# Will this change to a Trainium2 kernel pass its check?

The kernel runs 3 model parts in a row (opt, t5dec, granited) on the 8 cores of one Trainium2 chip. It is written with Tile and Bass and kept as a source tree under src/, which a build step joins into one file. The check builds it, runs it in the instruction-level simulator with the race detector on, and compares the outputs with a reference. The source before the change passes.

## The change

~~~diff
--- a/src/common/residual.py
+++ b/src/common/residual.py
@@ -3,8 +3,8 @@
 from src.common.kit import ALU, BF16, F32, G, J, KT, P, by_feature
 from src.common.project import accumulate
 from src.common.weave import Soon
-SCATTER = {"a": 7.0, "b": 9.0, "c": 10.0}
-GATHER = {"a": 9.0, "b": 13.0, "c": 14.0}
+SCATTER = {"a": 8.0, "b": 11.0, "c": 12.0}
+GATHER = {"a": 10.0, "b": 15.0, "c": 16.0}
 def send_sums(kit, grp, m, w, c=0):
     arena = kit.arena
     rows = kit.boxes.rows(grp, c)
--- a/src/common/stream.py
+++ b/src/common/stream.py
@@ -42,9 +42,6 @@
         for n in names:
             self.open += self.held.pop(n)
             del self.views[n]
-    def extend(self, offsets):
-        self.open += range(len(self.offsets), len(self.offsets) + len(offsets))
-        self.offsets = self.offsets + offsets
     def slot(self):
         k = self.open.pop(0)
         self.held.setdefault(self.name, []).append(k)
--- a/src/granited/layer.py
+++ b/src/granited/layer.py
@@ -3,7 +3,7 @@
 from src.granited import attention, cache, ffn, residual, weights
 from src.granited.config import B, HT, LAYERS
 from src.granited.consts import Consts
-GATHER = 5.5
+GATHER = 6.5
 class Granite:
     def __init__(self, kit, first_gain):
         self.kit, self.c, self.g, self.first_gain = kit, Consts(kit), weights.gains(kit), first_gain
--- a/src/layout.py
+++ b/src/layout.py
@@ -21,8 +21,6 @@
         plan[name] = [base + k * size for k in range(slots)]
         base += size * slots
     return base
-def slots(base, end):
-    return [base + 2 * SLOT * k for k in range((end - base) // (2 * SLOT))]
 def plan():
     out = {}
     boxes = stack(out, 0, CONSTS)
@@ -35,7 +33,7 @@
     tail = stack(out, later, t5.RINGS)
     end = stack(out, tail, opt.TAIL)
     assert stack(out, tail, GRANITED) <= end
-    out["w"] = slots(-(-end // 32) * 32, LIMIT)
-    out["w_more"] = slots(early, tail) + slots(source, shared)
+    weights = -(-end // 32) * 32
+    out["w"] = [weights + 2 * SLOT * k for k in range((LIMIT - weights) // (2 * SLOT))]
     return out
 
--- a/src/schedule.py
+++ b/src/schedule.py
@@ -19,7 +19,7 @@
 SENDS = 60
 E = mybir.EngineType
 BY_HAND = {E.PE, E.Activation, E.DVE, E.Pool}
-LOADS, CRITICAL, SOURCE, CHUNKS, TAIL_GROUP, KEYS, LATE = 0, 1, 9, 10, 12.5, 14, 20
+LOADS, CRITICAL, SOURCE, CHUNKS, TAIL_GROUP, KEYS, LATE = 0, 1, 9, 10, 14.5, 14, 20
 def run(tc, ins, outs):
     kit = Kit(tc, ins, outs)
     with ExitStack() as stack:
@@ -54,7 +54,9 @@
         opt_weights.plan_up(kit, 1)
         opt_weights.plan_down(kit, 1)
         t5_weights.plan_layer(kit)
+        t5_weights.plan_feed(kit, LEAD)
         granite_weights.plan(kit)
+        t5_weights.plan_feed(kit, TAIL)
     def run(self):
         kit, w = self.kit, self.kit.weaver
         kit.stream.window(4, None)
@@ -115,7 +117,6 @@
         for c in (1, 2):
             yield from collect.send(kit, CHUNK, self.late[c - 1], [(0, CHUNK.n, y0[c * P : (c + 1) * P, :], box.rows_tiles[c][:])], after)
         yield lambda: TAIL in self.t5.finished
-        kit.stream.extend(kit.arena.plan["w_more"])
         b16 = collect.rounded(kit, TAIL, self.t5.finished[TAIL], 4)
         yield from collect.send(kit, TAIL, b16, [(0, TAIL.n, y1[LEAD.total :, :], box.out_tile[LEAD.total :, :])])
 
--- a/src/t5dec/ffn.py
+++ b/src/t5dec/ffn.py
@@ -6,10 +6,12 @@
     slots = grp.slots(h)
     hid = arena.tile("t_hid", [P, HT, n], BF16, slot)
     for m in range(HT):
-        yield from kit.stream.need(f"t5gu{m}")
+        name = f"t5gu{m}{grp.name}"
+        yield from kit.stream.need(name)
         acc = arena.acc()
-        for a, w in enumerate(kit.stream.get(f"t5gu{m}")):
+        for a, w in enumerate(kit.stream.get(name)):
             feature_major(kit, grp.tokens(acc[:, a * n : (a + 1) * n]), w, 0, slots)
+        kit.stream.free(name)
         g = arena.tile("t_gate", [P, n], F32)
         nc.scalar.activation(out=g[:], in_=acc[:, :n], func=ACT.Gelu_apprx_tanh)
         nc.vector.tensor_tensor(out=hid[:, m, :], in0=g[:], in1=acc[:, n : 2 * n], op=ALU.mult)
--- a/src/t5dec/layer.py
+++ b/src/t5dec/layer.py
@@ -58,10 +58,9 @@
         self.passed("w_cq", "w_co")
         h = yield from self.normed(grp, "g_m")
         hid = yield from ffn.hidden(kit, grp, h, int(not lead))
-        self.passed(*(f"gu{m}" for m in range(HT)))
-        downs = [f"t5d{m}" for m in range(0, HT, 2)]
+        downs = [f"t5d{m}{grp.name}" for m in range(0, HT, 2)]
         yield from s.need(*downs)
         yield from self.added(grp, [hid[:, m, :] for m in range(HT)], [w for n in downs for w in s.get(n)])
-        self.passed(*(f"d{m}" for m in range(0, HT, 2)))
+        s.free(*downs)
         self.finished[grp] = self.x[grp]
 
--- a/src/t5dec/weights.py
+++ b/src/t5dec/weights.py
@@ -31,8 +31,9 @@
     s.plan("t5w_o", 1, lambda: output(kit, kit.ins["t5dec_w_o"]))
     s.plan("t5w_cq", 1, lambda: square(kit, kit.ins["t5dec_w_cq"]))
     s.plan("t5w_co", 1, lambda: output(kit, kit.ins["t5dec_w_co"]))
+def plan_feed(kit, grp):
     for m in range(HT):
-        s.plan(f"t5gu{m}", 1, lambda m=m: gate_up(kit, m))
+        kit.stream.plan(f"t5gu{m}{grp.name}", 1, lambda m=m: gate_up(kit, m))
     for m in range(0, HT, 2):
-        s.plan(f"t5d{m}", 1, lambda m=m: down(kit, m))
+        kit.stream.plan(f"t5d{m}{grp.name}", 1, lambda m=m: down(kit, m))
 
~~~

## Review

The diff drops the stream's extend, splits the T5 feed weights by group and changes the numbers in SCATTER, GATHER and TAIL_GROUP. How does src/common/stream.py, the file of the second hunk, hand out, hold and free its slots, and what orders a load into a reused slot?

~~~text
$ cat -n src/common/stream.py | sed -n '1,80p'
1	from src.common.exchange import AFTER
2	from src.common.kit import BF16, P
3	SLOT = 4096
4	RUN, RUN_LONG = 512, 1024
5	LANES = 3
6	FREELY = 1000
7	SECONDS = 3.6
8	class Stream:
9	    def __init__(self, kit):
10	        self.kit = kit
11	        self.offsets = kit.arena.plan["w"]
12	        self.open, self.held, self.views, self.due = list(range(len(self.offsets))), {}, {}, {}
13	        self.lanes = [kit.tc.alloc_semaphore(f"lane{n}") for n in range(LANES)]
14	        self.loads, self.clock, self.run, self.queue = 0, 0.0, RUN, []
15	        self.budget, self.pending, self.after = FREELY, 0, None
16	    def plan(self, name, slots, load):
17	        self.queue.append((name, slots, load))
18	    def hold(self):
19	        self.budget = 0
20	    def window(self, loads, after):
21	        self.budget, self.after = loads, after
22	    def loader(self):
23	        while self.queue:
24	            name, slots, load = self.queue.pop(0)
25	            self.pending = slots
26	            if slots:
27	                yield lambda: len(self.open) >= slots and self.budget >= slots
28	            self.budget, self.pending = self.budget - slots, 0
29	            self.name = name
30	            self.views[name] = load()
31	            self.due[name] = self.clock
32	            yield
33	    def need(self, *names):
34	        names_left = [n for n, _, _ in self.queue]
35	        last = max((names_left.index(n) + 1 for n in names if n in names_left), default=0)
36	        self.budget = max(self.budget, sum(slots for _, slots, _ in self.queue[:last]) + self.pending)
37	        yield lambda: all(n in self.views for n in names)
38	        yield max(0.0, max(self.due[n] for n in names) - self.kit.weaver.now)
39	    def get(self, name):
40	        return self.views[name]
41	    def free(self, *names):
42	        for n in names:
43	            self.open += self.held.pop(n)
44	            del self.views[n]
45	    def extend(self, offsets):
46	        self.open += range(len(self.offsets), len(self.offsets) + len(offsets))
47	        self.offsets = self.offsets + offsets
48	    def slot(self):
49	        k = self.open.pop(0)
50	        self.held.setdefault(self.name, []).append(k)
51	        return self.kit.arena.place(f"w{k}", self.offsets[k], [P, SLOT], BF16)
52	    def fill(self, tile, moves):
53	        sync = self.kit.nc.sync
54	        lane = self.lanes[self.loads % LANES]
55	        self.loads += 1
56	        self.clock = max(self.clock, self.kit.weaver.now) + SECONDS
57	        with self.kit.tc.tile_critical(name=f"load{self.loads}", done={(lane, 16 * len(moves)): [tile]}) as section:
58	            for out, src in moves:
59	                sync.dma_start(out=out, in_=src).then_inc(lane, 16)
60	        if self.after is not None:
61	            self.kit.tc.add_manual_dep(section, self.after.ins.name, AFTER, reason="loads wait for the exchange")
62	    def flat(self, src):
63	        n, tile = src.shape[1], self.slot()
64	        ways = max(1, min(2, n // self.run))
65	        runs = [t.rearrange("p (r n) -> p r n", n=n if ways == 1 else self.run) for t in (tile[:, :n], src)]
66	        self.fill(tile, [[r[:, a::ways, :] for r in runs] for a in range(ways)])
67	        return tile[:, :n]
68	    def blocks(self, src):
69	        _, a, n = src.shape
70	        tile = self.slot()
71	        view = tile[:, : a * n].rearrange("p (a n) -> p a n", n=n)
72	        self.fill(tile, [[t[:, :, at : min(at + self.run, n)] for t in (view, src)] for at in range(0, n, self.run)])
73	        return view
~~~

stream.py lines 43-51 return slots to the list and place a new tile at the same offset; line 24 takes loads in queue order, line 27 makes each wait for open slots and budget, and line 36 raises the budget for a need. From the schedule hunk: where do LEAD and TAIL stand in the queue, who calls hold and window, and how are the group priorities used?

~~~text
$ cat -n src/schedule.py | sed -n '1,80p'
1	from contextlib import ExitStack
2	from concourse import mybir
3	from src.common import collect, consts
4	from src.common.arena import Arena
5	from src.common.exchange import Exchange
6	from src.common.groups import CHUNK, LEAD, TAIL
7	from src.common.kit import TABLES, P, Kit
8	from src.common.mailbox import Mailboxes
9	from src.common.stream import FREELY, Stream
10	from src.common.vectors import ByFeature
11	from src.common.weave import Permits, Weaver
12	from src.granited import weights as granite_weights
13	from src.granited.layer import Granite
14	from src.layout import plan
15	from src.opt import weights as opt_weights
16	from src.opt.chain import Opt
17	from src.t5dec import weights as t5_weights
18	from src.t5dec.layer import Layer as T5
19	SENDS = 60
20	E = mybir.EngineType
21	BY_HAND = {E.PE, E.Activation, E.DVE, E.Pool}
22	LOADS, CRITICAL, SOURCE, CHUNKS, TAIL_GROUP, KEYS, LATE = 0, 1, 9, 10, 12.5, 14, 20
23	def run(tc, ins, outs):
24	    kit = Kit(tc, ins, outs)
25	    with ExitStack() as stack:
26	        kit.arena = Arena(kit, stack, plan())
27	        kit.boxes = Mailboxes(kit)
28	        kit.exchange = Exchange(kit, stack, kit.boxes.all, SENDS)
29	        kit.weaver, kit.stream = Weaver(kit), Stream(kit)
30	        kit.rows, kit.scores = Permits(len(kit.arena.plan["row"])), Permits(2)
31	        stack.enter_context(tc.manual_schedule(engines=BY_HAND))
32	        kit.nc.scalar.preload_act_table_set(TABLES)
33	        Program(kit).run()
34	class Program:
35	    def __init__(self, kit):
36	        self.kit = kit
37	        consts.identity(kit)
38	        self.opt = Opt(kit)
39	        self.features = ByFeature(kit, opt_weights.features(kit) | t5_weights.features(kit))
40	        self.biases = opt_weights.biases(kit)
41	        next(self.biases)
42	        consts.make(kit)
43	        self.loads()
44	    def loads(self):
45	        kit = self.kit
46	        opt_weights.plan_attention(kit, 0)
47	        t5_weights.plan_source_weights(kit)
48	        t5_weights.plan_source(kit, 0)
49	        opt_weights.plan_up(kit, 0)
50	        for q in (1, 2, 3):
51	            t5_weights.plan_source(kit, q)
52	        opt_weights.plan_down(kit, 0)
53	        opt_weights.plan_attention(kit, 1)
54	        opt_weights.plan_up(kit, 1)
55	        opt_weights.plan_down(kit, 1)
56	        t5_weights.plan_layer(kit)
57	        granite_weights.plan(kit)
58	    def run(self):
59	        kit, w = self.kit, self.kit.weaver
60	        kit.stream.window(4, None)
61	        w.add(LOADS, kit.stream.loader())
62	        w.add(CRITICAL, self.critical())
63	        w.add(SOURCE, self.prepare())
64	        for c in (1, 2):
65	            w.add(lambda c=c: CHUNKS + self.opt.stage[c], self.opt.chain(c))
66	        w.add(LATE, self.turn_vectors())
67	        w.add(LATE, self.outputs())
68	        w.run()
69	    def turn_vectors(self):
70	        self.vectors = self.features.turn()
71	        yield
72	        self.opt.take_vectors(self.vectors | next(self.biases))
73	    def prepare(self):
74	        kit = self.kit
75	        yield lambda: kit.exchange.used == 3
76	        kit.stream.window(FREELY, kit.first_arrived)
77	        consts.masks(kit)
78	        self.t5 = T5(kit, self.vectors)
79	        kit.weaver.add(LATE, self.late_constants())
80	        yield
~~~

From the schedule hunk at line 115: what do the lines around the removed extend call do, and which process issues the collective sends and their order?

~~~text
$ cat -n src/schedule.py | sed -n '81,140p'
81	        yield from self.t5.mem.task()
82	    def late_constants(self):
83	        yield 60.0
84	        self.granite = Granite(self.kit, self.vectors["granite"][:, 0, :])
85	    def critical(self):
86	        kit, opt = self.kit, self.opt
87	        yield from opt.chain(0)
88	        self.x0 = collect.rounded(kit, CHUNK, opt.result[0], 0)
89	        yield lambda: opt.done[1, "attended"] == 3
90	        t, g = self.t5, self.granite
91	        t.enter(self.x0)
92	        kit.weaver.add(TAIL_GROUP, t.task(TAIL))
93	        yield from t.task(LEAD)
94	        a16 = collect.rounded(kit, LEAD, t.finished[LEAD], 1)
95	        yield lambda: self.late is not None
96	        kit.weaver.add(KEYS, g.keys())
97	        kit.weaver.add(KEYS, self.small_rows(a16))
98	        yield from g.task(a16, kit.outs[2][:, :])
99	    def small_rows(self, a16):
100	        box = self.kit.boxes.out_tile[: LEAD.total, :]
101	        yield from collect.send(self.kit, LEAD, a16, [(0, LEAD.n, self.kit.outs[1][: LEAD.total, :], box)])
102	        yield 6.0
103	        self.granite.own(box)
104	    late = None
105	    def outputs(self):
106	        kit, opt, box = self.kit, self.opt, self.kit.boxes
107	        y0, y1 = kit.outs[0], kit.outs[1]
108	        yield lambda: len(opt.result) == 3
109	        self.late = [collect.rounded(kit, CHUNK, opt.result[c], 1 + c) for c in (1, 2)]
110	        used = kit.exchange.used
111	        yield lambda: kit.exchange.used > used + 2
112	        after = kit.exchange.arrived
113	        spans = [(0, LEAD.n, y0[: LEAD.total, :], box.full_tiles[2][: LEAD.total, :]), (LEAD.n, TAIL.n, y0[LEAD.total : P, :], box.full_tiles[2][LEAD.total :, :])]
114	        yield from collect.send(kit, CHUNK, self.x0, spans, after)
115	        for c in (1, 2):
116	            yield from collect.send(kit, CHUNK, self.late[c - 1], [(0, CHUNK.n, y0[c * P : (c + 1) * P, :], box.rows_tiles[c][:])], after)
117	        yield lambda: TAIL in self.t5.finished
118	        kit.stream.extend(kit.arena.plan["w_more"])
119	        b16 = collect.rounded(kit, TAIL, self.t5.finished[TAIL], 4)
120	        yield from collect.send(kit, TAIL, b16, [(0, TAIL.n, y1[LEAD.total :, :], box.out_tile[LEAD.total :, :])])
~~~

Schedule lines 54-57 queue the feed weights before granite, and line 92 runs TAIL beside LEAD at a priority; the diff puts TAIL feeds behind granite. From the layout hunk: who shares bytes with w and w_more, in particular the TAIL and GRANITED stacks?

~~~text
$ cat -n src/layout.py | sed -n '1,45p'
1	from src.common.consts import CONSTS
2	from src.common.mailbox import BOXES
3	from src.common.stream import SLOT
4	from src.granited.plan import RINGS as GRANITED
5	from src.opt import plan as opt
6	from src.t5dec import plan as t5
7	LIMIT = 212_700
8	KB = 1024
9	SHARED = [
10	    ("row", 4 * KB, 2),
11	    ("x_out", KB // 2, 5),
12	    ("n_sq", KB, 2),
13	    ("n_t", KB, 2),
14	    ("n_stat", 128, 8),
15	    ("n_part", 128, 4),
16	    ("a_stat", 32, 16),
17	]
18	def stack(plan, base, rings):
19	    for name, size, slots in rings:
20	        assert name not in plan and size % 32 == 0, name
21	        plan[name] = [base + k * size for k in range(slots)]
22	        base += size * slots
23	    return base
24	def slots(base, end):
25	    return [base + 2 * SLOT * k for k in range((end - base) // (2 * SLOT))]
26	def plan():
27	    out = {}
28	    boxes = stack(out, 0, CONSTS)
29	    source = stack(out, boxes, BOXES)
30	    shared = stack(out, source, t5.EARLY)
31	    early = stack(out, shared, SHARED)
32	    later = stack(out, early, opt.RINGS)
33	    assert stack(out, early, t5.ATTENTION) <= later
34	    stack(out, later, [("boot", KB // 2, 8)])
35	    tail = stack(out, later, t5.RINGS)
36	    end = stack(out, tail, opt.TAIL)
37	    assert stack(out, tail, GRANITED) <= end
38	    out["w"] = slots(-(-end // 32) * 32, LIMIT)
39	    out["w_more"] = slots(early, tail) + slots(source, shared)
40	    return out
~~~

From the stream's plan, need, free and budget: which loads are planned, and where are they freed?

~~~text
$ grep -rnE '\.plan\(|\bs\.(free|need|get)|stream\.(free|need|get|hold|window|extend)|passed|extend\(|plan_|SCATTER|GATHER' src
src/schedule.py:46:        opt_weights.plan_attention(kit, 0)
src/schedule.py:47:        t5_weights.plan_source_weights(kit)
src/schedule.py:48:        t5_weights.plan_source(kit, 0)
src/schedule.py:49:        opt_weights.plan_up(kit, 0)
src/schedule.py:51:            t5_weights.plan_source(kit, q)
src/schedule.py:52:        opt_weights.plan_down(kit, 0)
src/schedule.py:53:        opt_weights.plan_attention(kit, 1)
src/schedule.py:54:        opt_weights.plan_up(kit, 1)
src/schedule.py:55:        opt_weights.plan_down(kit, 1)
src/schedule.py:56:        t5_weights.plan_layer(kit)
src/schedule.py:57:        granite_weights.plan(kit)
src/schedule.py:60:        kit.stream.window(4, None)
src/schedule.py:76:        kit.stream.window(FREELY, kit.first_arrived)
src/schedule.py:118:        kit.stream.extend(kit.arena.plan["w_more"])
src/common/stream.py:45:    def extend(self, offsets):
src/common/residual.py:6:SCATTER = {"a": 7.0, "b": 9.0, "c": 10.0}
src/common/residual.py:7:GATHER = {"a": 9.0, "b": 13.0, "c": 14.0}
src/common/residual.py:31:    yield Soon(SCATTER[grp.name])
src/common/residual.py:37:    yield GATHER[grp.name]
src/t5dec/layer.py:26:    def passed(self, *names):
src/t5dec/layer.py:30:                self.kit.stream.free("t5" + n)
src/t5dec/layer.py:40:        yield from s.need("t5w_q", "t5w_k", "t5w_v")
src/t5dec/layer.py:42:        q = yield from self_attention.project(kit, grp, h, [s.get("t5w_" + n) for n in "qkv"], self.cache)
src/t5dec/layer.py:44:        self.passed("w_q", "w_k", "w_v")
src/t5dec/layer.py:47:        yield from s.need("t5w_o")
src/t5dec/layer.py:48:        yield from self.added(grp, mix, s.get("t5w_o"))
src/t5dec/layer.py:49:        self.passed("w_o")
src/t5dec/layer.py:52:        yield from s.need("t5w_cq")
src/t5dec/layer.py:53:        q = yield from cross_attention.queries(kit, grp, h, s.get("t5w_cq"))
src/t5dec/layer.py:56:        yield from s.need("t5w_co")
src/t5dec/layer.py:57:        yield from self.added(grp, mix, s.get("t5w_co"))
src/t5dec/layer.py:58:        self.passed("w_cq", "w_co")
src/t5dec/layer.py:61:        self.passed(*(f"gu{m}" for m in range(HT)))
src/t5dec/layer.py:63:        yield from s.need(*downs)
src/t5dec/layer.py:64:        yield from self.added(grp, [hid[:, m, :] for m in range(HT)], [w for n in downs for w in s.get(n)])
src/t5dec/layer.py:65:        self.passed(*(f"d{m}" for m in range(0, HT, 2)))
src/t5dec/memory.py:19:        wk, wv = s.get("t5w_ck"), s.get("t5w_cv")
src/t5dec/memory.py:31:        yield from s.need("t5w_ck", "t5w_cv")
src/t5dec/memory.py:33:            yield from s.need(f"t5mem{q}")
src/t5dec/memory.py:38:                yield from self.turn(s.get(f"t5mem{q}")[:, a, :], mem)
(112 lines in all)
~~~

Layout lines 38-39 show that w_more covers T5 memory which the new code never lends out, so no overlay is added; w alone must now serve. Which loads does src/granited get and free, and where does it use GATHER?

~~~text
$ grep -rnE 'plan\(|need\(|free\(|\.get\(|GATHER|exchange|RINGS|yield' src/granited
src/granited/layer.py:6:GATHER = 5.5
src/granited/layer.py:14:            yield from s.need(f"g{l}k", f"g{l}kt")
src/granited/layer.py:15:            kt = s.get(f"g{l}kt")[:].rearrange("p (b t) -> p b t", b=B)
src/granited/layer.py:16:            yield from cache.turn(self.kit, s.get(f"g{l}k"), kt)
src/granited/layer.py:17:            s.free(f"g{l}k")
src/granited/layer.py:20:        yield from self.kit.stream.need("g_block")
src/granited/layer.py:21:        self.c.blanks(self.kit.stream.get("g_block"))
src/granited/layer.py:23:        yield from self.exchange(full, x16[:], 1.0, 5)
src/granited/layer.py:25:    def exchange(self, box, mine, behind, loads):
src/granited/layer.py:27:        arrived = self.kit.exchange.gather(box, mine)
src/granited/layer.py:28:        yield GATHER + behind
src/granited/layer.py:32:        yield from self.exchange(full, self.mine[:], 0.7, loads)
src/granited/layer.py:39:        yield from s.need(f"g{l}q", f"g{l}kv")
src/granited/layer.py:41:        q, k = yield from attention.project(kit, c, xg, rstd, s.get(f"g{l}q"), s.get(f"g{l}kv"))
src/granited/layer.py:42:        s.free(f"g{l}q", f"g{l}kv")
src/granited/layer.py:43:        yield lambda: l in self.turned
src/granited/layer.py:45:        kt = s.get(f"g{l}kt")[:].rearrange("p (b t) -> p b t", b=B)
src/granited/layer.py:46:        yield kit.scores.free
src/granited/layer.py:50:        s.free(f"g{l}kt")
src/granited/layer.py:51:        yield 1.9
src/granited/layer.py:52:        yield from s.need(f"g{l}v")
src/granited/layer.py:53:        m = yield from attention.mix(kit, c, prob, s.get(f"g{l}v"))
src/granited/layer.py:54:        s.free(f"g{l}v")
src/granited/layer.py:56:        yield from self.exchange(mixes, m[:], 0.0, 1)
src/granited/layer.py:60:        yield from s.need(f"g{l}o")
src/granited/layer.py:61:        yield lambda: self.mine is not None
src/granited/layer.py:62:        self.mine = residual.add(self.kit, self.mine, s.get(f"g{l}o"), [mixes[:, k, :] for k in range(16)])
src/granited/layer.py:63:        s.free(f"g{l}o")
src/granited/layer.py:64:        return (yield from self.share(3))
src/granited/layer.py:68:        yield from s.need(*names)
src/granited/layer.py:70:        parts = [s.get(n) for n in names]
src/granited/layer.py:72:        s.free(*names)
src/granited/layer.py:74:        yield from self.exchange(hids, hid[:].rearrange("p m b -> p (m b)"), 2.0, 1)
src/granited/layer.py:79:        yield from s.need(*names)
src/granited/layer.py:80:        w = s.get(names[0]) + s.get(names[1])
src/granited/layer.py:82:        s.free(*names)
src/granited/layer.py:84:            return (yield from self.share(5))
src/granited/layer.py:86:        full = yield from self.enter(x16)
src/granited/layer.py:88:            mixes = yield from self.attend(l, full)
src/granited/layer.py:89:            full = yield from self.project(l, mixes)
(59 lines in all)
~~~

From the residual hunk: what do the steps around SCATTER and GATHER issue, and does the interval guard any mailbox, semaphore or the order on the engines?

~~~text
$ cat -n src/common/residual.py | sed -n '1,50p'
1	from src.common.exchange import BLOCKS, ROWS
2	from src.common.groups import LEAD
3	from src.common.kit import ALU, BF16, F32, G, J, KT, P, by_feature
4	from src.common.project import accumulate
5	from src.common.weave import Soon
6	SCATTER = {"a": 7.0, "b": 9.0, "c": 10.0}
7	GATHER = {"a": 9.0, "b": 13.0, "c": 14.0}
8	def send_sums(kit, grp, m, w, c=0):
9	    arena = kit.arena
10	    rows = kit.boxes.rows(grp, c)
11	    if grp is LEAD:
12	        y = arena.tile("y_a", [P, 512], BF16)
13	        acc = arena.acc()
14	        for j in range(J):
15	            accumulate(kit, acc[32 * j : 32 * j + 32, :], [(m[a], w[a][:, j * 512 : (j + 1) * 512]) for a in range(len(m))])
16	        for half in range(2):
17	            kit.evac(y[:, half * 256 : (half + 1) * 256], acc[:, half * 256 : (half + 1) * 256])
18	        kit.exchange.scatter(rows, y[:], BLOCKS)
19	    else:
20	        yield kit.rows.free
21	        k = kit.rows.take()
22	        y = arena.tile("row", [grp.total, 2048], BF16, k)
23	        for n in range(4):
24	            acc = arena.acc()
25	            accumulate(kit, acc[: grp.total, :], [(m[a], w[a][:, n * 512 : (n + 1) * 512]) for a in range(len(m))])
26	            kit.evac(y[:, n * 512 : (n + 1) * 512], acc[: grp.total, :])
27	            if n < 3:
28	                yield Soon(0.0)
29	        kit.exchange.scatter(rows, y[:], ROWS)
30	        kit.rows.give(k)
31	    yield Soon(SCATTER[grp.name])
32	    return rows
33	def share(kit, grp, h, c=0):
34	    full = kit.boxes.full(grp, c)
35	    arrived = kit.exchange.gather(full, h[:])
36	    kit.first_arrived = kit.first_arrived or arrived
37	    yield GATHER[grp.name]
38	    return full
39	def fold(kit, grp, rows, x, new):
40	    nc = kit.nc
41	    ps = kit.arena.acc()
42	    pick = kit.pick[grp.name][:]
43	    if grp is LEAD:
44	        cols = rows.rearrange("t (p g) -> t g p", g=G)
45	        n = J * grp.n
46	        for g in range(G):
47	            kit.mm(ps[:, g * n : (g + 1) * n], cols[:, g, :], pick)
48	        split = lambda t: t.rearrange("p (j g i) -> p j g i", j=J, g=G)
49	        nc.vector.tensor_tensor(out=split(new[:]), in0=ps[:, : grp.width].rearrange("p (g j i) -> p j g i", g=G, j=J), in1=split(x[:]), op=ALU.add)
50	        return new
~~~

From the import in src/common/residual.py and the exchange object of schedule line 28: how are exchanges ordered and counted, and what does a send wait for?

~~~text
$ cat -n src/common/exchange.py | sed -n '1,70p'
1	from concourse import mybir
2	from src.common.kit import CORES
3	GROUP = [list(range(CORES))]
4	TO_SLOTS = "R p f -> S p R f"
5	ROWS = "R (S i) f -> S (R i) f"
6	BLOCKS = "R (j S i) f -> S (j R i) f"
7	AFTER = mybir.DependencyInfo(mybir.DependencyClass.Sync, mybir.DependencyReason.DATA)
8	class Exchange:
9	    def __init__(self, kit, stack, boxes, sends):
10	        self.kit, self.used, self.arrived = kit, 0, None
11	        self.cc = stack.enter_context(kit.tc.collective(replica_groups=GROUP, shared_outs=boxes, sems=sends))
12	    def send(self, out, mine, after=None, **pattern):
13	        sem = self.cc.sems[self.used]
14	        self.used += 1
15	        inc = self.cc.remote_dma_broadcast_einops(out, mine, remote_sem=sem, **pattern)
16	        if after is not None:
17	            self.kit.tc.add_manual_dep(self.cc.last_trigger.ins, after.ins.name, AFTER, reason="the mailbox's last reader")
18	        self.arrived = self.cc.wait_inc(sem, inc, acquire=[out])
19	        return self.arrived
20	    def gather(self, out, mine, pattern=TO_SLOTS, after=None):
21	        return self.send(out, mine, after, repeat=pattern)
22	    def scatter(self, out, mine, pattern=ROWS):
23	        return self.send(out, mine, rearrange=pattern, sizes={"j": 4} if "j" in pattern else None)
~~~

Residual lines 31 and 37 yield an interval between an exchange and its reader; exchange lines 13-18 give each send its own semaphore in program order, with an after edge only where the caller passes one. Which boxes share memory, so that the changed interleaving could bring a remote write before a reader on another core?

~~~text
$ cat -n src/common/mailbox.py | sed -n '1,60p'
1	from src.common.groups import CHUNK, LEAD, TAIL
2	from src.common.kit import BF16, CORES, F32, P
3	BOXES = [("box_rows", 4096, 3), ("box_full", 4096, 3), ("box_a", 2048, 1), ("box_out", 4096, 1)]
4	class Mailboxes:
5	    def __init__(self, kit):
6	        tile = lambda name, n: kit.arena.tile(name, [P, n], BF16)
7	        self.rows_tiles = [tile("box_rows", 2048) for _ in range(3)]
8	        self.full_tiles = [tile("box_full", 2048) for _ in range(3)]
9	        self.a_tile, self.out_tile = tile("box_a", 1024), tile("box_out", 2048)
10	        self.all = [t[:] for t in (*self.rows_tiles, *self.full_tiles, self.a_tile, self.out_tile)]
11	    def rows(self, grp, c=0):
12	        return self.a_tile[:, :512] if grp is LEAD else self.rows_tiles[c][: grp.total, :]
13	    def full(self, grp, c=0):
14	        tile = self.a_tile[:, 512:] if grp is LEAD else self.full_tiles[c][:, : CORES * grp.width]
15	        return tile.rearrange("p (r f) -> p r f", r=CORES)
16	    def entry(self):
17	        return self.full_tiles[1][:, :512].rearrange("p (r f) -> p r f", r=CORES)
18	    def mixes(self):
19	        return self.full_tiles[1][:, 512:1024].rearrange("p (r f) -> p r f", r=CORES)
20	    def residual(self):
21	        return self.full_tiles[1][:, 1024:].bitcast(F32).rearrange("p (r f) -> p r f", r=CORES)
22	    def hidden(self):
23	        return self.a_tile[:].rearrange("p (r f) -> p r f", r=CORES)
~~~

The granite grep showed keys, keyed tiles and many exchanges in src/granited/layer.py. Which weights does granite hold at once while the T5 TAIL feeds queue behind them?

~~~text
$ cat -n src/granited/layer.py | sed -n '7,86p'
7	class Granite:
8	    def __init__(self, kit, first_gain):
9	        self.kit, self.c, self.g, self.first_gain = kit, Consts(kit), weights.gains(kit), first_gain
10	        self.turned, self.mine = set(), None
11	    def keys(self):
12	        s = self.kit.stream
13	        for l in range(LAYERS):
14	            yield from s.need(f"g{l}k", f"g{l}kt")
15	            kt = s.get(f"g{l}kt")[:].rearrange("p (b t) -> p b t", b=B)
16	            yield from cache.turn(self.kit, s.get(f"g{l}k"), kt)
17	            s.free(f"g{l}k")
18	            self.turned.add(l)
19	    def enter(self, x16):
20	        yield from self.kit.stream.need("g_block")
21	        self.c.blanks(self.kit.stream.get("g_block"))
22	        full = self.kit.boxes.entry()
23	        yield from self.exchange(full, x16[:], 1.0, 5)
24	        return full.rearrange("p r (k i) -> p k r i", i=4)
25	    def exchange(self, box, mine, behind, loads):
26	        self.kit.stream.hold()
27	        arrived = self.kit.exchange.gather(box, mine)
28	        yield GATHER + behind
29	        self.kit.stream.window(loads, arrived)
30	    def share(self, loads):
31	        full = self.kit.boxes.residual()
32	        yield from self.exchange(full, self.mine[:], 0.7, loads)
33	        return full.rearrange("p r (m b) -> p (r m) b", m=2)
34	    def own(self, rows):
35	        self.mine = residual.own_part(self.kit, rows)
36	    def attend(self, l, full):
37	        kit, c, s = self.kit, self.c, self.kit.stream
38	        gain = self.g["g_a"][:, l, :] if l else self.first_gain
39	        yield from s.need(f"g{l}q", f"g{l}kv")
40	        xg, rstd = residual.normed(kit, c, full, gain)
41	        q, k = yield from attention.project(kit, c, xg, rstd, s.get(f"g{l}q"), s.get(f"g{l}kv"))
42	        s.free(f"g{l}q", f"g{l}kv")
43	        yield lambda: l in self.turned
44	        prob = kit.arena.tile("g_prob", [P, 2, P + B], BF16)
45	        kt = s.get(f"g{l}kt")[:].rearrange("p (b t) -> p b t", b=B)
46	        yield kit.scores.free
47	        permit = kit.scores.take()
48	        softmax.rows(kit, attention.scores(kit, permit, c, q, k, kt), prob[:], "g_stat")
49	        kit.scores.give(permit)
50	        s.free(f"g{l}kt")
51	        yield 1.9
52	        yield from s.need(f"g{l}v")
53	        m = yield from attention.mix(kit, c, prob, s.get(f"g{l}v"))
54	        s.free(f"g{l}v")
55	        mixes = kit.boxes.mixes()
56	        yield from self.exchange(mixes, m[:], 0.0, 1)
57	        return mixes.rearrange("p r (t b) -> p (r t) b", b=B)
58	    def project(self, l, mixes):
59	        s = self.kit.stream
60	        yield from s.need(f"g{l}o")
61	        yield lambda: self.mine is not None
62	        self.mine = residual.add(self.kit, self.mine, s.get(f"g{l}o"), [mixes[:, k, :] for k in range(16)])
63	        s.free(f"g{l}o")
64	        return (yield from self.share(3))
65	    def feed(self, l, full):
66	        kit, s = self.kit, self.kit.stream
67	        names = [f"g{l}w_{n}{h}" for n in ("gate", "up") for h in range(2)]
68	        yield from s.need(*names)
69	        xg, rstd = residual.normed(kit, self.c, full, self.g["g_m"][:, l, :])
70	        parts = [s.get(n) for n in names]
71	        hid = ffn.hidden(kit, xg, rstd, parts[0] + parts[1], parts[2] + parts[3])
72	        s.free(*names)
73	        hids = kit.boxes.hidden()
74	        yield from self.exchange(hids, hid[:].rearrange("p m b -> p (m b)"), 2.0, 1)
75	        return hids.rearrange("p r (m b) -> p (r m) b", b=B)
76	    def down(self, l, hids):
77	        s = self.kit.stream
78	        names = [f"g{l}w_down{h}" for h in range(2)]
79	        yield from s.need(*names)
80	        w = s.get(names[0]) + s.get(names[1])
81	        self.mine = residual.add(self.kit, self.mine, w, [hids[:, k, :] for k in range(CORES * HT)])
82	        s.free(*names)
83	        if l < LAYERS - 1:
84	            return (yield from self.share(5))
85	    def task(self, x16, out):
86	        full = yield from self.enter(x16)
~~~

Granite layer lines 25-29 zero the budget at every exchange, while stream line 36 raises it once per need: a TAIL need made before such a hold may be lost. Mailbox lines 11-23 reuse box_full 1 and box_a. From own_part and add in granite's layer lines 35 and 62: which boxes do they read and on which engines, beside TAIL's scatters?

~~~text
$ cat -n src/granited/residual.py | sed -n '1,60p'
1	from concourse import bass
2	from src.common.kit import ACT, ALU, BF16, D, F32, P
3	from src.common.project import accumulate
4	from src.granited.config import B, EPS, RES
5	def own_part(kit, rows):
6	    nc, arena = kit.nc, kit.arena
7	    pid = nc.vector.partition_id()
8	    mine = arena.tile("g_mine", [B, 2 * P], BF16)
9	    nc.vector.tensor_copy(out=mine[:], in_=rows[:, bass.ds(pid * (2 * P), 2 * P)])
10	    tp = arena.turn()
11	    cols = mine[:].rearrange("b (p m) -> b m p", m=2)
12	    for m in range(2):
13	        kit.flip(tp[:, m * B : (m + 1) * B], cols[:, m, :])
14	    own = arena.tile("g_own", [P, 2 * B], F32)
15	    nc.vector.tensor_copy(out=own[:], in_=tp[:, : 2 * B])
16	    return own
17	def normed(kit, c, x, gain):
18	    nc, arena = kit.nc, kit.arena
19	    shape = list(x.shape)
20	    wide = (lambda t: t) if len(shape) == 3 else (lambda t: t.rearrange("p k (r i) -> p k r i", i=4))
21	    scale = gain.unsqueeze(2) if len(shape) == 3 else gain.unsqueeze(2).unsqueeze(3)
22	    xg = arena.tile("g_xg", [P, 16, B], BF16)
23	    nc.vector.tensor_tensor(out=wide(xg[:]), in0=x, in1=scale.to_broadcast(shape), op=ALU.mult)
24	    sq = arena.tile("g_sq", [P, 16, B], BF16)
25	    nc.scalar.activation(out=wide(sq[:]), in_=x, func=ACT.Square)
26	    ps = arena.acc()
27	    accumulate(kit, ps[:, :B], [(c.ones[:], sq[:, k, :]) for k in range(16)])
28	    rstd = arena.tile("g_rstd", [P, B], F32)
29	    nc.scalar.activation(out=rstd[:], in_=ps[:, :B], func=ACT.Ln, scale=1.0 / D, bias=kit.eps[EPS][:])
30	    nc.scalar.activation(out=rstd[:], in_=rstd[:], func=ACT.Exp, scale=-0.5)
31	    return xg, rstd[:]
32	def odd(w, m):
33	    return w.rearrange("p (f m) -> p m f", m=2)[:, m, :]
34	def add(kit, own, w, tokens):
35	    acc = kit.arena.acc()
36	    for m in range(2):
37	        accumulate(kit, acc[:, m * B : (m + 1) * B], [(odd(a, m), t) for a, t in zip(w, tokens)])
38	    new = kit.arena.tile("g_own", [P, 2 * B], F32)
39	    kit.nc.vector.scalar_tensor_tensor(out=new[:], in0=acc[:, : 2 * B], scalar=RES, in1=own[:], op0=ALU.mult, op1=ALU.add)
40	    return new
41	def finish(kit, own, out):
42	    nc, arena = kit.nc, kit.arena
43	    own16 = arena.tile("g_mix", [P, 2 * B], BF16)
44	    nc.vector.tensor_copy(out=own16[:], in_=own[:])
45	    tp = arena.turn()
46	    for m in range(2):
47	        kit.flip(tp[:B, m * P : (m + 1) * P], own16[:, m * B : (m + 1) * B])
48	    mine = arena.tile("g_mine", [B, 2 * P], BF16)
49	    nc.vector.tensor_copy(out=mine[:].rearrange("b (p m) -> b m p", m=2), in_=tp[:B, : 2 * P].rearrange("b (m p) -> b m p", m=2))
50	    rows = kit.boxes.rows_tiles[0][:B, :]
51	    kit.exchange.gather(rows, mine[:], "R b f -> S b (R f)")
52	    nc.sync.dma_start(out=out, in_=rows)
~~~

Stream lines 32-38 and granite lines 25-29 leave the lost budget open. From those: in what order does granite plan its loads, how many layers are there, and what does a weaver with nothing ready do?

~~~text
$ grep -rnE 's\.plan\(|stream\.plan\(|^(B, )?.*LAYERS.*=|stuck|assert|raise |for .* in .*LAYERS|class (TAIL|LEAD)|LEAD.*= |TAIL.*= ' src
src/schedule.py:22:LOADS, CRITICAL, SOURCE, CHUNKS, TAIL_GROUP, KEYS, LATE = 0, 1, 9, 10, 12.5, 14, 20
src/schedule.py:57:        granite_weights.plan(kit)
src/common/groups.py:17:LEAD = Group("a", 4)
src/common/groups.py:18:TAIL = Group("b", 12)
src/common/weave.py:17:        assert able, f"at {self.now:.0f} us every task waits for another"
src/common/consts.py:10:    assert at + need <= len(units), name
src/t5dec/weights.py:24:        kit.stream.plan("t5" + n, 1, lambda n=n: square(kit, kit.ins["t5dec_" + n]))
src/t5dec/weights.py:26:    kit.stream.plan(f"t5mem{q}", 1, lambda: source(kit, q))
src/t5dec/weights.py:30:        s.plan("t5" + n, 1, lambda n=n: square(kit, kit.ins["t5dec_" + n]))
src/t5dec/weights.py:31:    s.plan("t5w_o", 1, lambda: output(kit, kit.ins["t5dec_w_o"]))
src/t5dec/weights.py:32:    s.plan("t5w_cq", 1, lambda: square(kit, kit.ins["t5dec_w_cq"]))
src/t5dec/weights.py:33:    s.plan("t5w_co", 1, lambda: output(kit, kit.ins["t5dec_w_co"]))
src/t5dec/weights.py:35:        s.plan(f"t5gu{m}", 1, lambda m=m: gate_up(kit, m))
src/t5dec/weights.py:37:        s.plan(f"t5d{m}", 1, lambda m=m: down(kit, m))
src/layout.py:20:        assert name not in plan and size % 32 == 0, name
src/layout.py:33:    assert stack(out, early, t5.ATTENTION) <= later
src/layout.py:37:    assert stack(out, tail, GRANITED) <= end
src/build.py:87:            assert isinstance(n.ctx, ast.Load) and n.lineno == n.end_lineno, f"{at}: not supported"
src/opt/chain.py:38:        for l in range(LAYERS):
src/opt/config.py:1:LAYERS = 2
src/opt/plan.py:10:TAIL = [
src/opt/weights.py:37:        s.plan(f"opt{l}{n}", 1, lambda n=n: square(kit, i["opt_w_" + n][l]))
src/opt/weights.py:38:    s.plan(f"opt{l}o", 1, lambda: output(kit, i["opt_w_o"][l]))
src/opt/weights.py:40:    kit.stream.plan(f"opt{l}up", 4, lambda: up(kit, l))
src/opt/weights.py:42:    kit.stream.plan(f"opt{l}down", 4, lambda: down(kit, l))
src/granited/config.py:1:LAYERS = 3
src/granited/layer.py:13:        for l in range(LAYERS):
src/granited/layer.py:87:        for l in range(LAYERS):
src/granited/weights.py:48:    s.plan("g_run", 0, lambda: setattr(s, "run", RUN_LONG))
src/granited/weights.py:49:    s.plan("g_block", 1, empty)
src/granited/weights.py:50:    for l in range(LAYERS):
src/granited/weights.py:51:        s.plan(f"g{l}k", 1, lambda l=l: past(kit, "k", l))
src/granited/weights.py:52:        s.plan(f"g{l}kt", 1, empty)
src/granited/weights.py:53:        s.plan(f"g{l}q", 1, lambda l=l: query(kit, l))
src/granited/weights.py:54:        s.plan(f"g{l}kv", 1, lambda l=l: key_value(kit, l))
src/granited/weights.py:55:        s.plan(f"g{l}v", 1, lambda l=l: past(kit, "v", l))
src/granited/weights.py:56:        s.plan(f"g{l}o", 1, lambda l=l: output(kit, l))
src/granited/weights.py:59:                s.plan(f"g{l}{name}{h}", 1, lambda l=l, name=name, m=m, h=h: half(kit, name, l, m, h))
~~~

The last greps gave three granite layers, their queue order, and an assert at src/common/weave.py line 17 for tasks that all wait. finish in src/granited/residual.py lines 50-52 gathers into rows_tiles[0] and starts a DMA that reads it. The length of w was not shown, so a lost budget stays open. Does the check report a race on rows_tiles[0], or something else?

## Verdict

1. The change queues a separate TAIL copy of the T5 feed weights behind granite's loads (schedule.py 57), drops w_more and changes intervals.
2. SBUF overlay: layout.py 38-39 made w_more over T5 bytes, lent once TAIL had finished. No slot lies there now, so this hazard closes.
3. Intervals: residual.py 31 and 37 yield between send and reader; exchange.py 13-18 gives each send its own semaphore and wait. They guard no data.
4. Mailbox: TAIL scatters its sums into rows_tiles[0] (mailbox.py 12, common/residual.py 10 and 29). Granite's finish gathers into rows_tiles[0][:B] and starts a sync DMA reading it (granited/residual.py 50-52). Neither send passes an after. Before, the TAIL feed used LEAD's weights, so its last scatter likely came long before finish, with granite exchanges between. Now its down weights load behind all of granite's, so its last scatter likely follows finish. A core's own arrival does not show that another core's output DMA has finished reading; no line read orders that DMA before the remote write. This risk weighs most and likely fires.
5. Budget: granited/layer.py 26 zeroes it and stream.py 36 raises it once per need, so a TAIL need can be lost. The window of 1 at layer.py 74 helps if the last down weights are already loaded. Neither w's length nor this timing was shown; a deadlock stays open, weighed below the race.

Forecast: data race.

## The check

~~~text
tile_stack_opt_t5dec_granited.py: 43 modules, 1768 lines
E   concourse.bass_interp.WorkerRaceCondition: Worker process crashed during simulation: 1 (exit code 1), 3 (exit code 1), 4 (exit code 1), 5 (exit code 1), 6 (exit code 1), 7 (exit code 1), 8 (exit code 1)
E   Worker 1 raised bass_rust.RaceCondition: Multi-core race on box_rows0_100: prior op issued by core 0, current op issued by core 1 (detected on core 0)
E   WRITE(box_rows0_100) without proper synchronization with prior op WRITE(box_rows0_100) that updates collective_52_88 to 2, but this WRITE only waited on collective_52_88 >= 0.
E   Prior Instruction I-7096 :  PL RemoteDMABroadcastHostgenTriggerAnt wait:S[DVE_88]>=490 out=[dt.bfloat16@box_rows0_100_set:[[2048, 32], [1, 2048]]] in=[dt.bfloat16@g_mine0_7094_set:[[256, 32], [1, 256]]] contiguous_bytes=512 remote_sem=153 remote_sem_name=collective_52_88 local_sem_update=SyncUpdate(sync_type='semaphore', id=177, ant_name='DMAHOSTGEN1_88', update_mode='sem-add-imm', update_value=16, update_reg=None) src_stride_d=0 src_stride_i=262144 src_stride_j=0 dst_stride_s=512 dst_stride_i=262144 dst_stride_j=0 dim_i=32 dim_j=1 dst_shared=False cce=0 cce_dtype=0 replica_group_size=8 port_peer_only=False  layer=timed_kernel
E   Current Instruction I-7128 :  PL RemoteDMABroadcastHostgenTriggerAnt wait:S[Activation_88]>=268 out=[dt.bfloat16@box_rows0_100_set:[[2048, 96], [1, 2048]]] in=[dt.bfloat16@row0_7099_set:[[2048, 96], [1, 2048]]] contiguous_bytes=4096 remote_sem=154 remote_sem_name=collective_53_88 local_sem_update=SyncUpdate(sync_type='semaphore', id=178, ant_name='DMAHOSTGEN2_88', update_mode='sem-add-imm', update_value=16, update_reg=None) src_stride_d=3145728 src_stride_i=262144 src_stride_j=0 dst_stride_s=3145728 dst_stride_i=262144 dst_stride_j=0 dim_i=12 dim_j=1 dst_shared=False cce=0 cce_dtype=0 replica_group_size=8 port_peer_only=False  layer=timed_kernel
E   Prior WRITE AP: PhysicalAccessPattern(ap=[[2048, 32], [1, 256]], offset=0, dtype=dt.bfloat16, dynamic_ap_info=None, memref='box_rows0_100', memsetref='box_rows0_100_set', shape_register=None, bass_ap=None)
E   Current WRITE AP: PhysicalAccessPattern(ap=[[2048, 12], [1, 2048]], offset=24576, dtype=dt.bfloat16, dynamic_ap_info=None, memref='box_rows0_100', memsetref='box_rows0_100_set', shape_register=None, bass_ap=None)
E   Shadow view of prior WRITE:3117
E   Shadow view of current WRITE:1730
E   Prior Instruction Traceback:
E     File "test_sim_stack_opt_t5dec_granited.py", line 1161, in test_tile_stack_opt_t5dec_granited
E       _rtest()
E     File "test_sim_stack_opt_t5dec_granited.py", line 867, in test_tile_stack_opt_t5dec_granited
E       _ret = tile_stack_opt_t5dec_granited_kernel(tc, ins, outs)
E     File "src/main.py:6, in tile_stack_opt_t5dec_granited_kernel
E       schedule__run(tc, ins, outs)
E     File "src/schedule.py:33, in schedule__run
E       schedule__Program(kit).run()
E     File "src/schedule.py:70, in run
E       w.run()
E     File "src/common/weave.py:25, in run
E       item = next(task.gen)
E     File "src/schedule.py:100, in critical
E       yield from g.task(a16, kit.outs[2][:, :])
E     File "src/granited/layer.py:92, in task
E       granited_residual__finish(self.kit, self.mine, out)
E     File "src/granited/residual.py:51, in granited_residual__finish
E       kit.exchange.gather(rows, mine[:], "R b f -> S b (R f)")
E     File "src/common/exchange.py:21, in gather
E       return self.send(out, mine, after, repeat=pattern)
E     File "src/common/exchange.py:15, in send
E       inc = self.cc.remote_dma_broadcast_einops(out, mine, remote_sem=sem, **pattern)
E     File "concourse/tile.py", line 989, in remote_dma_broadcast_einops
E     File "concourse/bass.py", line 830, in remote_dma_broadcast_einops
E   Current Instruction Traceback:
E     File "test_sim_stack_opt_t5dec_granited.py", line 1161, in test_tile_stack_opt_t5dec_granited
E       _rtest()
E     File "test_sim_stack_opt_t5dec_granited.py", line 867, in test_tile_stack_opt_t5dec_granited
...
E       trigger = self.tc.nc.gpsimd.remote_dma_broadcast_einops(
E     File "concourse/bass.py", line 830, in remote_dma_broadcast_einops
E   (The other workers' errors are in this exception's `raised`, and on stderr.)
1 failed
~~~

## Finding the cause

The check names two writes to box_rows0: finish's gather I-7096 on collective_52, then TAIL's scatter I-7128 on collective_53, which waited on collective_52 >= 0. From mailbox lines 7-23: who uses each box over the whole of src/, so that one may serve finish apart from TAIL?

~~~text
$ grep -rnE 'boxes|full_tiles|rows_tiles|out_tile|a_tile|box\.|mixes\(|entry\(|residual\(\)' src
src/schedule.py:8:from src.common.mailbox import Mailboxes
src/schedule.py:27:        kit.boxes = Mailboxes(kit)
src/schedule.py:28:        kit.exchange = Exchange(kit, stack, kit.boxes.all, SENDS)
src/schedule.py:102:        box = self.kit.boxes.out_tile[: LEAD.total, :]
src/schedule.py:108:        kit, opt, box = self.kit, self.opt, self.kit.boxes
src/schedule.py:115:        spans = [(0, LEAD.n, y0[: LEAD.total, :], box.full_tiles[2][: LEAD.total, :]), (LEAD.n, TAIL.n, y0[LEAD.total : P, :], box.full_tiles[2][LEAD.total :, :])]
src/schedule.py:118:            yield from collect.send(kit, CHUNK, self.late[c - 1], [(0, CHUNK.n, y0[c * P : (c + 1) * P, :], box.rows_tiles[c][:])], after)
src/schedule.py:121:        yield from collect.send(kit, TAIL, b16, [(0, TAIL.n, y1[LEAD.total :, :], box.out_tile[LEAD.total :, :])])
src/common/mailbox.py:4:class Mailboxes:
src/common/mailbox.py:7:        self.rows_tiles = [tile("box_rows", 2048) for _ in range(3)]
src/common/mailbox.py:8:        self.full_tiles = [tile("box_full", 2048) for _ in range(3)]
src/common/mailbox.py:9:        self.a_tile, self.out_tile = tile("box_a", 1024), tile("box_out", 2048)
src/common/mailbox.py:10:        self.all = [t[:] for t in (*self.rows_tiles, *self.full_tiles, self.a_tile, self.out_tile)]
src/common/mailbox.py:12:        return self.a_tile[:, :512] if grp is LEAD else self.rows_tiles[c][: grp.total, :]
src/common/mailbox.py:14:        tile = self.a_tile[:, 512:] if grp is LEAD else self.full_tiles[c][:, : CORES * grp.width]
src/common/mailbox.py:16:    def entry(self):
src/common/mailbox.py:17:        return self.full_tiles[1][:, :512].rearrange("p (r f) -> p r f", r=CORES)
src/common/mailbox.py:18:    def mixes(self):
src/common/mailbox.py:19:        return self.full_tiles[1][:, 512:1024].rearrange("p (r f) -> p r f", r=CORES)
src/common/mailbox.py:21:        return self.full_tiles[1][:, 1024:].bitcast(F32).rearrange("p (r f) -> p r f", r=CORES)
src/common/mailbox.py:23:        return self.a_tile[:].rearrange("p (r f) -> p r f", r=CORES)
src/common/exchange.py:9:    def __init__(self, kit, stack, boxes, sends):
src/common/exchange.py:11:        self.cc = stack.enter_context(kit.tc.collective(replica_groups=GROUP, shared_outs=boxes, sems=sends))
src/common/residual.py:10:    rows = kit.boxes.rows(grp, c)
src/common/residual.py:34:    full = kit.boxes.full(grp, c)
src/layout.py:26:    boxes = stack(out, 0, CONSTS)
src/layout.py:27:    source = stack(out, boxes, BOXES)
src/granited/layer.py:22:        full = self.kit.boxes.entry()
src/granited/layer.py:31:        full = self.kit.boxes.residual()
src/granited/layer.py:55:        mixes = kit.boxes.mixes()
src/granited/layer.py:73:        hids = kit.boxes.hidden()
src/granited/residual.py:50:    rows = kit.boxes.rows_tiles[0][:B, :]
~~~

From the traceback's line 92 in src/granited/layer.py: what runs between the last residual exchange and finish in the last layer?

~~~text
$ cat -n src/granited/layer.py | sed -n '83,93p'
83	        if l < LAYERS - 1:
84	            return (yield from self.share(5))
85	    def task(self, x16, out):
86	        full = yield from self.enter(x16)
87	        for l in range(LAYERS):
88	            mixes = yield from self.attend(l, full)
89	            full = yield from self.project(l, mixes)
90	            hids = yield from self.feed(l, full)
91	            full = yield from self.down(l, hids)
92	        residual.finish(self.kit, self.mine, out)
~~~

From schedule lines 101 and 114-120, which pass boxes to collect.send: what does that function write into them, and does it touch any box beyond those passed?

~~~text
$ cat -n src/common/collect.py | sed -n '1,50p'
1	from src.common.kit import BF16, G, J, P
2	def rounded(kit, grp, x, k):
3	    x16 = kit.arena.tile("x_out", [P, grp.width], BF16, k)
4	    kit.nc.vector.tensor_copy(out=x16[:], in_=x[:])
5	    return x16
6	def send(kit, grp, x16, spans, after=None):
7	    nc, arena = kit.nc, kit.arena
8	    yield kit.rows.free
9	    slot = kit.rows.take()
10	    rows = arena.tile("row", [grp.n, 2048], BF16, slot)
11	    dst = rows[:].rearrange("i (j p g) -> i j g p", j=J, g=G)
12	    own = grp.grid(x16[:])
13	    for half in range(2):
14	        ps = arena.turn()
15	        for a in range(8):
16	            kit.flip(ps[: grp.n, a * P : (a + 1) * P], own[:, 8 * half + a, :])
17	        for a in range(2):
18	            kit.evac(dst[:, 2 * half + a], ps[: grp.n, a * 512 : (a + 1) * 512].rearrange("i (g p) -> i g p", g=G))
19	        yield 2.0
20	    for first, n, out, box in spans:
21	        kit.exchange.gather(box, rows[first : first + n, :], "R i f -> S (R i) f", after)
22	        nc.sync.dma_start(out=out, in_=box)
23	    kit.rows.give(slot)
~~~

Granite layer line 71 calls ffn.hidden with xg and rstd made by normed from the residual box. Does the hidden tile depend on both the DVE and the Activation reader of that box?

~~~text
$ cat -n src/granited/ffn.py | sed -n '1,40p'
1	from src.common.kit import ACT, ALU, BF16, F32, P
2	from src.common.project import accumulate
3	from src.granited.config import B, HT
4	def hidden(kit, xg, rstd, gate, up):
5	    nc, arena = kit.nc, kit.arena
6	    acc = arena.acc()
7	    for n, w in enumerate((gate, up)):
8	        for m in range(HT):
9	            at = (n * HT + m) * B
10	            accumulate(kit, acc[:, at : at + B], [(w[k].rearrange("p (f m) -> p m f", m=HT)[:, m, :], xg[:, k, :]) for k in range(16)])
11	    g, u, e = (arena.tile("g_gate", [P, HT, B], F32) for _ in range(3))
12	    scale = rstd.unsqueeze(1).to_broadcast([P, HT, B])
13	    half = lambda n: acc[:, n * HT * B : (n + 1) * HT * B].rearrange("p (m b) -> p m b", m=HT)
14	    nc.vector.tensor_tensor(out=g[:], in0=half(0), in1=scale, op=ALU.mult)
15	    nc.vector.tensor_scalar(out=e[:], in0=g[:], scalar1=-80.0, scalar2=None, op0=ALU.max)
16	    nc.scalar.activation(out=e[:], in_=e[:], func=ACT.Exp, scale=-1.0)
17	    nc.vector.tensor_tensor(out=u[:], in0=half(1), in1=scale, op=ALU.mult)
18	    nc.vector.tensor_tensor(out=g[:], in0=g[:], in1=u[:], op=ALU.mult)
19	    nc.vector.tensor_scalar(out=e[:], in0=e[:], scalar1=1.0, scalar2=None, op0=ALU.add)
20	    nc.vector.reciprocal(out=e[:], in_=e[:])
21	    hid = arena.tile("g_hid", [P, HT, B], BF16)
22	    nc.vector.tensor_tensor(out=hid[:], in0=g[:], in1=e[:], op=ALU.mult)
23	    return hid
~~~

The lines read show that the hidden tile depends on both readers of the residual box, and that granite makes no exchange between its last hidden gather and finish. The grep over src/ lists rows_tiles[0] in finish and, by group, rows for TAIL and chunk 0; full_tiles[1] carries granite's own entry, mixes and residual. Does a finish through full_tiles[1] run without a race?

The message names box_rows0: finish's gather (src/granited/residual.py 51, I-7096, collective_52) is followed by a 96-row write on collective_53 (I-7128) which waited for collective_52 >= 0, so nothing orders it after the other cores' gathers. The 96 rows from a "row" tile match TAIL's scatter in src/common/residual.py 29 into rows_tiles[0], mailbox.py 12. The setting line is t5_weights.plan_feed(kit, TAIL) placed behind granite_weights.plan in schedule.py: TAIL's down weights now load after granite's, so its last scatter falls after finish. The box full_tiles[1], which mailbox.py 14 also gives to opt's chunk 1 earlier, is free at that point: granite's mixes are consumed before the residual share, and its residual by DVE and Activation in normed, on which the hidden gather depends; finish depends on the hidden arrivals of all cores.

~~~diff
--- a/src/granited/residual.py
+++ b/src/granited/residual.py
@@ -47,7 +47,7 @@
         kit.flip(tp[:B, m * P : (m + 1) * P], own16[:, m * B : (m + 1) * B])
     mine = arena.tile("g_mine", [B, 2 * P], BF16)
     nc.vector.tensor_copy(out=mine[:].rearrange("b (p m) -> b m p", m=2), in_=tp[:B, : 2 * P].rearrange("b (m p) -> b m p", m=2))
-    rows = kit.boxes.rows_tiles[0][:B, :]
+    rows = kit.boxes.full_tiles[1][:B, :]
     kit.exchange.gather(rows, mine[:], "R b f -> S b (R f)")
     nc.sync.dma_start(out=out, in_=rows)
 
~~~

The check likely passes: TAIL keeps box_rows0 for itself, while granite's last gather reuses its own box after every core has read it. The build schedule likely stays the same, with finish before TAIL's last scatter, and no race on either box is reported.

~~~text
tile_stack_opt_t5dec_granited.py: 43 modules, 1768 lines
Relative error of output 0 in the simulator: 4.762e-03
Relative error of output 1 in the simulator: 6.260e-03
Relative error of output 2 in the simulator: 7.118e-03
1 passed
~~~

## Why

In src/schedule.py the change plans TAIL's feed weights behind granite's. finish in src/granited/residual.py gathers into rows_tiles[0], the box that src/common/mailbox.py also gives TAIL's scatter. The check raised RaceCondition on box_rows0: finish's gather (collective_52), issued by core 0, was the prior write, and a 96-row write on collective_53, issued by core 1, had waited only for collective_52 >= 0. The printed traceback of that write is cut; its 96 rows and its "row" source match TAIL's scatter. Moving finish to full_tiles[1] alone made the check pass. No run isolates the plan order from the changed intervals or the dropped w_more.

In these runs the shared box held while one set of T5 feed weights was planned before granite's; it raced with TAIL's set planned behind them, and that plan order passed once finish used full_tiles[1].

Read before the verdict: src/common/stream.py:1-80, src/schedule.py:1-80, src/schedule.py:81-140, src/layout.py:1-45, src/common/residual.py:1-50, src/common/exchange.py:1-70, src/common/mailbox.py:1-60, src/granited/layer.py:7-86, src/granited/residual.py:1-60.
